# Will this change to a Trainium2 kernel pass its check?

The kernel runs 3 model parts in a row (electra, cnx2, lstm) on the 8 cores of one Trainium2 chip. It is written with Tile and Bass and kept as a source tree under src/, which a build step joins into one file. The check builds it, runs it in the instruction-level simulator with the race detector on, and compares the outputs with a reference. The source before the change passes.

## The change

~~~diff
--- a/src/common/weave.py
+++ b/src/common/weave.py
@@ -31,9 +31,8 @@
             while quanta and name in self.stages:
                 self.step(name)
                 quanta -= 1
-    def race(self, between):
+    def race(self):
         while self.stages:
             for name in reversed([*self.stages]):
-                self.window(name, 5)
-            between()
+                self.step(name)
 
--- a/src/lstm/chain.py
+++ b/src/lstm/chain.py
@@ -7,7 +7,7 @@
 from src.lstm.config import CHUNKS, STEPS
 EMITS = ("cnx2 emit", "electra emit a", "electra emit b")
 def run(env):
-    side = env.side
+    side, projection = env.side, tail.Projection(env)
     side.finish("electra b")
     env.nc.scalar.preload_act_table(ACT.Sigmoid)
     side.finish("lstm prepare")
@@ -24,14 +24,17 @@
         side.go("unpack", 1)
         if i + 1 < STEPS:
             ps = recur.drive(env, i + 1)
+        if i > 0:
+            projection.step(i - 1)
+            for c, (first, steps) in enumerate(CHUNKS):
+                if first + steps == i:
+                    side.add(names[c], tail.tail(env, c, projection.ps))
         side.share(EMITS, 2 if i < 4 else 1)
         warm(env, 1 if any(n in side.stages for n in names) else 6)
-        for name in names:
-            side.window(name, 2)
-        for c, (first, steps) in enumerate(CHUNKS):
-            if first + steps == i + 1:
-                side.add(names[c], tail.tail(env, c))
-    warm(env, 3)
+        side.share(names, 2)
+    warm(env, 6)
+    projection.step(STEPS - 1)
     side.finish(*EMITS)
-    side.race(lambda: warm(env, 4))
+    side.add(names[-1], tail.tail(env, len(CHUNKS) - 1, projection.ps))
+    side.race()
 
--- a/src/lstm/config.py
+++ b/src/lstm/config.py
@@ -15,11 +15,11 @@
     "lstm_b_m": (SPLIT,),
     "lstm_w_mup": (None, SPLIT),
     "lstm_b_mup": (SPLIT,),
-    "lstm_w_mdown": (SPLIT, None),
+    "lstm_w_mdown": (None, SPLIT),
     "lstm_b_mdown": (SPLIT,),
 }
-CHUNKS = ((0, 4), (4, 4), (8, 2), (10, 2))
-BANKS = {"prepare": (5, 6), "gates": (0, 1), "proj": (2, 3), "flip": (4,), "up": (5,), "down": (5, 6), "fold": (4,)}
+CHUNKS = ((0, 4), (4, 4), (8, 3), (11, 1))
+BANKS = {"prepare": (5, 6), "gates": (0, 1), "proj": (2, 3), "flip": (4,), "up": (5,), "down": (6,)}
 def slot(kt):
     j, t = divmod(kt, 3)
     return (2 * j + t, 0) if t < 2 else (2 * j, 1)
--- a/src/lstm/load.py
+++ b/src/lstm/load.py
@@ -26,7 +26,7 @@
     out = by_unit("l_wo", t("l_wo")[:], i["w_o"][:, :])
     up = by_unit("l_up", t("l_up")[:], i["w_mup"][:, :])
     wide = i["w_mdown"][:, :].rearrange("(k p) c -> p k c", p=128)
-    down = [("l_down", t("l_down")[:, m], wide[:, m]) for m in range(3)]
+    down = [("l_down", t("l_down")[:, k : k + 4], wide[:, k : k + 4]) for k in range(0, 24, 4)]
     return {"in": w_in, "small": small, "back": back, "out": out, "up": up, "down": down}
 def clear_pads(env):
     env.nc.gpsimd.memset(env.tile("l_h")[:, WIDE:], 0.0)
--- a/src/lstm/plan.py
+++ b/src/lstm/plan.py
@@ -1,6 +1,6 @@
 from src.common.env import BF16, F32
 from src.common.vectors import rows_plan
-from src.lstm.config import CHUNKS, D, GATES, HT, KT, MINE, OWN, SEQ, STEPS, WIDE, XK
+from src.lstm.config import CHUNKS, GATES, HT, KT, MINE, OWN, SEQ, STEPS, WIDE, XK
 HID = [("lstm_b_mup", 1)]
 PLAN = rows_plan("l_hid", HID, MINE, "c_load", "l_tail")
 PLAN |= {
@@ -13,7 +13,7 @@
     "l_wo": ([128, KT, OWN], BF16, "c_load", "l_tail"),
     "l_bo": ([1, OWN], BF16, "c_load", "l_tail"),
     "l_up": ([128, KT, MINE], BF16, "c_load", "l_tail"),
-    "l_down": ([128, HT, D], BF16, "c_load", "l_tail"),
+    "l_down": ([128, 8 * HT, OWN], BF16, "c_load", "l_tail"),
     "l_bdown": ([1, OWN], BF16, "c_load", "l_tail"),
     "l_g": ([128, OWN], BF16, "c_load", "l_tail"),
     "l_b": ([128, OWN], BF16, "c_load", "l_tail"),
@@ -38,8 +38,7 @@
         f"l_znT_{i}": ([128, 2, n], BF16, "l_recur", "l_tail"),
         f"l_hin_{i}": ([128, KT, n], BF16, "c_fold_1", "l_tail"),
         f"l_hid_{i}": ([128, HT, n], BF16, "l_recur", "l_tail"),
-        f"l_part_{i}": ([n, 8, OWN], BF16, "l_recur", "l_tail"),
-        f"l_got_{i}": ([n, 8, OWN], BF16, "c_fold_1", "l_tail"),
+        f"l_hall_{i}": ([128, 8, HT, n], BF16, "c_fold_1", "l_tail"),
         f"l_y_{i}": ([n, OWN], BF16, "l_recur", "l_tail"),
     }
 PLAN[f"l_rows"] = ([CHUNKS[-1][1] * SEQ, 8, OWN], BF16, "c_fold_1", "l_tail")
--- a/src/lstm/tail.py
+++ b/src/lstm/tail.py
@@ -1,51 +1,33 @@
 from src.common.env import ACT, ALU
 from src.common.norms import inverse_root
-from src.common.pipeline import accumulate
 from src.common.transposes import flip
 from src.common.vectors import column
-from src.common.weave import AWAY
 from src.lstm.config import BANKS, CHUNKS, EPS, HT, KT, OWN, SEQ, slot
 from src.lstm.plan import HID
 def tiles(env, i):
     return lambda name: env.tile(f"l_{name}_{i}")
 def bias_row(env, ps, n, bias):
     env.nc.tensor.matmul(ps, lhsT=env.tile("ones")[0:1, :n], rhs=bias, start=True, stop=False)
-def project(env, i):
-    nc, (first, steps) = env.nc, CHUNKS[i]
-    ps = env.arena.turn(BANKS["proj"], [steps * SEQ, OWN], name="proj")
-    spots = [ps[s * SEQ : (s + 1) * SEQ, :] for s in range(steps)]
-    for out in spots:
+class Projection:
+    def __init__(self, env):
+        self.env, self.ps = env, None
+    def step(self, i):
+        env, nc = self.env, self.env.nc
+        first, steps = next(c for c in CHUNKS if c[0] <= i < sum(c))
+        if i == first:
+            self.ps = env.arena.turn(BANKS["proj"], [steps * SEQ, OWN], name="proj")
+        out = self.ps[(i - first) * SEQ : (i - first + 1) * SEQ, :]
         bias_row(env, out, SEQ, env.tile("l_bo")[:])
-    for kt in range(KT):
-        q, b = slot(kt)
-        for s, out in enumerate(spots):
-            nc.tensor.matmul(out, lhsT=env.tile("l_trail")[:, first + s + 1, q, b, :], rhs=env.tile("l_wo")[:, kt, :], start=False, stop=kt == KT - 1)
-    return ps
-def up(env, i, m):
-    nc, t, n, w, cols = env.nc, tiles(env, i), CHUNKS[i][1] * SEQ, env.tile("l_up"), env.tile("l_hid_cols")
-    ps = env.arena.turn(BANKS["up"], [128, n], name="lup")
-    pairs = [(w[:, kt, m * 128 : (m + 1) * 128], t("hin")[:, kt, :]) for kt in range(KT)]
-    relu = lambda: nc.scalar.activation(t("hid")[:, m, :], ps[:], ACT.Relu, bias=column(env, "l_hid", HID, "lstm_b_mup")[:, m : m + 1])
-    with env.pipes["side"].section(f"up_{i}_{m}") as s:
-        full = s.fill(ps, accumulate(ps[:], pairs), [w, t("hin")])
-        s.run("scalar", relu, [t("hid"), cols], [full], empties=[ps])
-def down(env, i, blocks):
-    nc, t, n, w = env.nc, tiles(env, i), CHUNKS[i][1] * SEQ, env.tile("l_down")
-    with env.pipes["side"].section(f"down_{i}_{blocks[0]}") as s:
-        for c in blocks:
-            ps = env.arena.turn(BANKS["down"], [n, 2, OWN], name="part")
-            pairs = [(t("hid")[:, m, :], w[:, m, c * 2 * OWN : (c + 1) * 2 * OWN]) for m in range(HT)]
-            full = s.fill(ps, accumulate(ps[:].rearrange("p s c -> p (s c)"), pairs), [w, t("hid")])
-            engine, copy = ("vector", nc.vector.tensor_copy) if c % 2 else ("scalar", nc.scalar.copy)
-            s.run(engine, lambda: copy(t("part")[:, 2 * c : 2 * c + 2, :], ps[:]), [t("part")], [full], empties=[ps])
-def tail(env, i):
+        for kt in range(KT):
+            q, b = slot(kt)
+            nc.tensor.matmul(out, lhsT=env.tile("l_trail")[:, i + 1, q, b, :], rhs=env.tile("l_wo")[:, kt, :], start=False, stop=kt == KT - 1)
+def tail(env, i, ps):
     nc, t, (first, steps) = env.nc, tiles(env, i), CHUNKS[i]
     n, rows = steps * SEQ, slice(first * SEQ, (first + steps) * SEQ)
-    ps = project(env, i)
     nc.vector.tensor_tensor(t("z")[:], ps[:], t("res")[:], ALU.add)
     nc.vector.bn_stats(t("stats")[:], t("z")[:])
     env.exchange.gather(t("all_stats")[:], t("stats")[:], "R p c -> S p R c")
-    yield AWAY
+    yield
     small, zn, znT, out = t("small"), t("zn"), t("znT"), t("hin")
     nc.vector.bn_aggr(small[:, 0:2], t("all_stats")[:].rearrange("p r c -> p (r c)"))
     inverse_root(env, small[:, 2:3], small[:, 1:2], EPS)
@@ -56,19 +38,25 @@
     flip(env, znT[0:64, 1:2, :], [t("znb")[:, 128:192]], BANKS["flip"], nc.vector.tensor_copy)
     pairs = [(out[:, 0:8, :], znT[:, 0, :]), (out[:, 8:12, :], znT[0:64, 1, :])]
     env.exchange.send(pairs, out[:], repeat="R (b u) n -> S (R u) b n", sizes={"u": 16})
-    yield AWAY
+    yield
     for m in range(HT):
-        up(env, i, m)
+        ups = env.arena.turn(BANKS["up"], [128, n], name="lup")
+        for kt in range(KT):
+            nc.tensor.matmul(ups[:], lhsT=env.tile("l_up")[:, kt, m * 128 : (m + 1) * 128], rhs=out[:, kt, :], start=kt == 0, stop=kt == KT - 1)
+        nc.scalar.activation(t("hid")[:, m, :], ups[:], ACT.Relu, bias=column(env, "l_hid", HID, "lstm_b_mup")[:, m : m + 1])
+        if n > 32:
+            env.exchange.gather(t("hall")[:, :, m, :], t("hid")[:, m, :], "R p n -> S p R n")
+            yield
+    if n == 32:
+        env.exchange.gather(t("hall")[:], t("hid")[:], "R p m n -> S p R m n")
         yield
-    down(env, i, (0, 1))
-    yield
-    down(env, i, (2, 3))
-    env.exchange.scatter(t("got")[:], t("part")[:], "R p S c -> S p R c")
-    yield AWAY
-    ys = env.arena.turn(BANKS["fold"], [n, OWN], name="lfold")
+    ys = env.arena.turn(BANKS["down"], [n, OWN], name="ldown")
     bias_row(env, ys[:], n, env.tile("l_bdown")[:])
-    for r in range(8):
-        nc.tensor.matmul(ys[:], lhsT=env.tile("ident")[:n, :n], rhs=t("got")[:, r, :], start=False, stop=r == 7)
+    for m in range(HT):
+        for r in range(8):
+            nc.tensor.matmul(ys[:], lhsT=t("hall")[:, r, m, :], rhs=env.tile("l_down")[:, HT * r + m, :], start=False, stop=(m, r) == (HT - 1, 7))
+        if m < HT - 1:
+            yield
     nc.vector.tensor_tensor(t("y")[:], ys[:], t("z")[:], ALU.add)
     if i == len(CHUNKS) - 1:
         env.exchange.gather(env.tile("l_rows")[:], t("y")[:], "R p c -> S p R c")
@@ -76,6 +64,6 @@
         return
     every = env.dram["y2"]
     env.exchange.gather(every[rows, :].rearrange("p (r c) -> p r c", r=8), t("y")[:], "R p c -> S p R c")
-    yield AWAY
+    yield
     nc.sync.dma_start(out=env.outs[2][rows, :], in_=every[rows, :])
 
--- a/src/schedule.py
+++ b/src/schedule.py
@@ -45,8 +45,8 @@
 def open_second_round(env):
     y1 = env.dram["y1"] = env.nc.dram_tensor("y1_rows", [384, 768], BF16)
     y2 = env.dram["y2"] = env.nc.dram_tensor("y2_rows", [384, 1536], BF16)
-    names = ["l_xin_0", "l_xin_1", "l_xin_2", "l_trail", "l_rows", *(f"l_{t}_{i}" for i in range(len(CHUNKS)) for t in ("all_stats", "hin", "got"))]
-    env.exchange.open(len(PIECES) + 1 + 3 + 2 + STEPS + 1 + 4 * len(CHUNKS), [env.tile(n)[:] for n in names] + [env.dram["y0"][:, :], y1[:, :], y2[:, :]], stream="lstm")
+    names = ["l_xin_0", "l_xin_1", "l_xin_2", "l_trail", "l_rows", *(f"l_{t}_{i}" for i in range(len(CHUNKS)) for t in ("all_stats", "hin", "hall"))]
+    env.exchange.open(len(PIECES) + 1 + 3 + 2 + STEPS + 1 + sum(4 if steps == 1 else 6 for _, steps in CHUNKS), [env.tile(n)[:] for n in names] + [env.dram["y0"][:, :], y1[:, :], y2[:, :]], stream="lstm")
 def next_round(env):
     env.exchange.close()
     open_second_round(env)
~~~

## Review

The diff moves the LSTM tail from scatter of partial sums to a gather of hidden units, splits projection per step, and changes banks and window calls. Which files exist under src, so that the placement and exchange code can be found?

~~~text
$ wc -l src/*
    1 src/NAME
  206 src/build.py
   53 src/cnx2/chain.py
   16 src/cnx2/config.py
   21 src/cnx2/conv.py
   26 src/cnx2/emit.py
   20 src/cnx2/fold.py
   36 src/cnx2/load.py
   56 src/cnx2/mlp.py
   42 src/cnx2/plan.py
   17 src/cnx2/window.py
   52 src/common/arena.py
   20 src/common/consts.py
   26 src/common/env.py
   22 src/common/exchange.py
   60 src/common/norms.py
   54 src/common/pipeline.py
   41 src/common/stream.py
    8 src/common/transposes.py
   36 src/common/vectors.py
    9 src/common/views.py
   11 src/common/warm.py
   38 src/common/weave.py
   40 src/electra/attend.py
   56 src/electra/chain.py
   28 src/electra/config.py
   19 src/electra/emit.py
   34 src/electra/load.py
   39 src/electra/plan.py
   39 src/electra/project.py
   58 src/electra/rows.py
   36 src/lstm/chain.py
   25 src/lstm/config.py
   40 src/lstm/load.py
   46 src/lstm/plan.py
   35 src/lstm/recur.py
   80 src/lstm/tail.py
    8 src/main.py
   76 src/schedule.py
 1530 total
~~~

The listing showed the 39 file entries, among them src/common/arena.py, exchange.py, pipeline.py, weave.py and src/lstm/tail.py. How does src/common/arena.py place tiles and PSUM banks, and what makes one user of a bank wait for another?

~~~text
$ cat -n src/common/arena.py | sed -n '1,52p'
1	import concourse.bass as bass
2	from src.common.env import BF16, F32
3	SBUF_BYTES = 207 * 1024
4	BANK_BYTES = 2048
5	BANKS = 8
6	SIZE = {BF16: 2, F32: 4}
7	def width(shape, dtype):
8	    n = SIZE[dtype]
9	    for d in shape[1:]:
10	        n *= d
11	    return -(-n // 32) * 32
12	def lay_out(plan, order):
13	    at = {stage: i for i, stage in enumerate(order)}
14	    placed, offsets = [], {}
15	    for name, (shape, dtype, first, last) in sorted(plan.items(), key=lambda kv: (-width(*kv[1][:2]), kv[0])):
16	        a, b, w = at[first], at[last], width(shape, dtype)
17	        assert a <= b, name
18	        busy = sorted((lo, hi) for lo, hi, c, d in placed if not (d < a or b < c))
19	        spot = 0
20	        for lo, hi in busy:
21	            if spot + w <= lo:
22	                break
23	            spot = max(spot, hi)
24	        offsets[name] = spot
25	        placed.append((spot, spot + w, a, b))
26	        assert spot + w <= SBUF_BYTES, f"{name}: SBUF is full at {spot + w}"
27	    return offsets, max(hi for _, hi, _, _ in placed)
28	class Arena:
29	    def __init__(self, tc, stack, plan, order):
30	        self.plan, self.tiles, self.lasting = plan, {}, {}
31	        self.offsets, self.used = lay_out(plan, order)
32	        self.sbuf = stack.enter_context(tc.tile_pool(name="arena", bufs=1))
33	        self.psum = stack.enter_context(tc.tile_pool(name="banks", bufs=1, space=bass.MemoryType.PSUM))
34	        self.turns = {}
35	    def tile(self, name):
36	        if name not in self.tiles:
37	            shape, dtype, _, _ = self.plan[name]
38	            self.tiles[name] = self.sbuf.tile(list(shape), dtype, name=name, tag=name, offset=self.offsets[name])
39	        return self.tiles[name]
40	    def bank(self, at, shape, dtype=F32, name="bank"):
41	        assert at * BANK_BYTES + width(shape, dtype) <= BANKS * BANK_BYTES
42	        return self.psum.tile(list(shape), dtype, name=f"{name}_{at}", tag=f"{name}_{at}_{self.count()}", offset=at * BANK_BYTES)
43	    def fixed(self, key, at, shape, dtype=F32):
44	        if key not in self.lasting:
45	            self.lasting[key] = self.bank(at, shape, dtype, name=key)
46	        return self.lasting[key]
47	    def count(self):
48	        self.turns["n"] = self.turns.get("n", 0) + 1
49	        return self.turns["n"]
50	    def turn(self, banks, shape, dtype=F32, name="turn"):
51	        k = self.turns[banks] = self.turns.get(banks, -1) + 1
52	        return self.bank(banks[k % len(banks)], shape, dtype, name)
~~~

The listing showed src/common/exchange.py with 22 lines. How are gather, scatter, send and open counted and ordered there, and what count does open take?

~~~text
$ cat -n src/common/exchange.py | sed -n '1,22p'
1	from contextlib import ExitStack
2	from src.common.env import GROUPS
3	class Exchange:
4	    def __init__(self, env):
5	        self.env, self.stack, self.round, self.taken = env, None, None, 0
6	    def open(self, sems, landings, stream=None):
7	        self.stack, self.taken = ExitStack(), 0
8	        self.round = self.stack.enter_context(self.env.tc.collective(replica_groups=GROUPS, shared_outs=landings, sems=sems, stream=stream))
9	    def close(self):
10	        assert self.taken == len(self.round.sems), (self.taken, len(self.round.sems))
11	        self.stack.close()
12	        self.round = None
13	    def send(self, pairs, landing, **pattern):
14	        sem, total = self.round.sems[self.taken], 0
15	        self.taken += 1
16	        for out, in_ in pairs:
17	            total += self.round.remote_dma_broadcast_einops(out, in_, remote_sem=sem, **pattern)
18	        self.round.wait_inc(sem, total, acquire=[landing])
19	    def gather(self, out, in_, pattern, landing=None, **how):
20	        self.send([(out, in_)], out if landing is None else landing, repeat=pattern, **how)
21	    def scatter(self, out, in_, pattern, landing=None, **how):
22	        self.send([(out, in_)], out if landing is None else landing, rearrange=pattern, **how)
~~~

The listing showed src/common/weave.py with 38 lines. What do window, share, step, race, finish and AWAY do with the yielded values there?

~~~text
$ cat -n src/common/weave.py | sed -n '1,38p'
1	DONE, AWAY = object(), object()
2	def run_all(stage):
3	    for _ in stage:
4	        pass
5	class Side:
6	    def __init__(self):
7	        self.stages = {}
8	    def add(self, name, stage):
9	        assert name not in self.stages, name
10	        self.stages[name] = stage
11	    def step(self, name):
12	        got = next(self.stages[name], DONE)
13	        if got is DONE:
14	            del self.stages[name]
15	        return got
16	    def go(self, name, quanta=1):
17	        for _ in range(quanta):
18	            if name not in self.stages:
19	                return
20	            self.step(name)
21	    def window(self, name, quanta):
22	        for _ in range(quanta):
23	            if name not in self.stages or self.step(name) in (AWAY, DONE):
24	                return
25	    def finish(self, *names):
26	        for name in names:
27	            while name in self.stages:
28	                self.step(name)
29	    def share(self, names, quanta):
30	        for name in names:
31	            while quanta and name in self.stages:
32	                self.step(name)
33	                quanta -= 1
34	    def race(self, between):
35	        while self.stages:
36	            for name in reversed([*self.stages]):
37	                self.window(name, 5)
38	            between()
~~~

The listing showed src/lstm/chain.py with 36 lines. In which order does the loop drive recurrence, tails and emits before the change?

~~~text
$ cat -n src/lstm/chain.py | sed -n '1,36p'
1	from src.cnx2 import emit
2	from src.common.env import ACT
3	from src.common.warm import warm
4	from src.electra import emit as e_emit
5	from src.electra.config import SECOND
6	from src.lstm import recur, tail
7	from src.lstm.config import CHUNKS, STEPS
8	EMITS = ("cnx2 emit", "electra emit a", "electra emit b")
9	def run(env):
10	    side = env.side
11	    side.finish("electra b")
12	    env.nc.scalar.preload_act_table(ACT.Sigmoid)
13	    side.finish("lstm prepare")
14	    side.add("cnx2 emit", emit.emit(env))
15	    side.add("electra emit b", e_emit.emit(env, SECOND))
16	    side.add("unpack", emit.unpack(env))
17	    warm(env, 4)
18	    side.go("unpack")
19	    env.stream.advance("l_xin_2")
20	    names = [f"tail {c}" for c in range(len(CHUNKS))]
21	    ps = recur.drive(env, 0)
22	    for i in range(STEPS):
23	        recur.step(env, i, ps)
24	        side.go("unpack", 1)
25	        if i + 1 < STEPS:
26	            ps = recur.drive(env, i + 1)
27	        side.share(EMITS, 2 if i < 4 else 1)
28	        warm(env, 1 if any(n in side.stages for n in names) else 6)
29	        for name in names:
30	            side.window(name, 2)
31	        for c, (first, steps) in enumerate(CHUNKS):
32	            if first + steps == i + 1:
33	                side.add(names[c], tail.tail(env, c))
34	    warm(env, 3)
35	    side.finish(*EMITS)
36	    side.race(lambda: warm(env, 4))
~~~

Those lines showed that arena.turn makes a fresh pool tile at a fixed offset per call, that send takes one semaphore per call, and that close asserts taken equals the number opened. What does the whole old src/lstm/tail.py do with its banks and exchanges?

~~~text
$ cat -n src/lstm/tail.py | sed -n '1,80p'
1	from src.common.env import ACT, ALU
2	from src.common.norms import inverse_root
3	from src.common.pipeline import accumulate
4	from src.common.transposes import flip
5	from src.common.vectors import column
6	from src.common.weave import AWAY
7	from src.lstm.config import BANKS, CHUNKS, EPS, HT, KT, OWN, SEQ, slot
8	from src.lstm.plan import HID
9	def tiles(env, i):
10	    return lambda name: env.tile(f"l_{name}_{i}")
11	def bias_row(env, ps, n, bias):
12	    env.nc.tensor.matmul(ps, lhsT=env.tile("ones")[0:1, :n], rhs=bias, start=True, stop=False)
13	def project(env, i):
14	    nc, (first, steps) = env.nc, CHUNKS[i]
15	    ps = env.arena.turn(BANKS["proj"], [steps * SEQ, OWN], name="proj")
16	    spots = [ps[s * SEQ : (s + 1) * SEQ, :] for s in range(steps)]
17	    for out in spots:
18	        bias_row(env, out, SEQ, env.tile("l_bo")[:])
19	    for kt in range(KT):
20	        q, b = slot(kt)
21	        for s, out in enumerate(spots):
22	            nc.tensor.matmul(out, lhsT=env.tile("l_trail")[:, first + s + 1, q, b, :], rhs=env.tile("l_wo")[:, kt, :], start=False, stop=kt == KT - 1)
23	    return ps
24	def up(env, i, m):
25	    nc, t, n, w, cols = env.nc, tiles(env, i), CHUNKS[i][1] * SEQ, env.tile("l_up"), env.tile("l_hid_cols")
26	    ps = env.arena.turn(BANKS["up"], [128, n], name="lup")
27	    pairs = [(w[:, kt, m * 128 : (m + 1) * 128], t("hin")[:, kt, :]) for kt in range(KT)]
28	    relu = lambda: nc.scalar.activation(t("hid")[:, m, :], ps[:], ACT.Relu, bias=column(env, "l_hid", HID, "lstm_b_mup")[:, m : m + 1])
29	    with env.pipes["side"].section(f"up_{i}_{m}") as s:
30	        full = s.fill(ps, accumulate(ps[:], pairs), [w, t("hin")])
31	        s.run("scalar", relu, [t("hid"), cols], [full], empties=[ps])
32	def down(env, i, blocks):
33	    nc, t, n, w = env.nc, tiles(env, i), CHUNKS[i][1] * SEQ, env.tile("l_down")
34	    with env.pipes["side"].section(f"down_{i}_{blocks[0]}") as s:
35	        for c in blocks:
36	            ps = env.arena.turn(BANKS["down"], [n, 2, OWN], name="part")
37	            pairs = [(t("hid")[:, m, :], w[:, m, c * 2 * OWN : (c + 1) * 2 * OWN]) for m in range(HT)]
38	            full = s.fill(ps, accumulate(ps[:].rearrange("p s c -> p (s c)"), pairs), [w, t("hid")])
39	            engine, copy = ("vector", nc.vector.tensor_copy) if c % 2 else ("scalar", nc.scalar.copy)
40	            s.run(engine, lambda: copy(t("part")[:, 2 * c : 2 * c + 2, :], ps[:]), [t("part")], [full], empties=[ps])
41	def tail(env, i):
42	    nc, t, (first, steps) = env.nc, tiles(env, i), CHUNKS[i]
43	    n, rows = steps * SEQ, slice(first * SEQ, (first + steps) * SEQ)
44	    ps = project(env, i)
45	    nc.vector.tensor_tensor(t("z")[:], ps[:], t("res")[:], ALU.add)
46	    nc.vector.bn_stats(t("stats")[:], t("z")[:])
47	    env.exchange.gather(t("all_stats")[:], t("stats")[:], "R p c -> S p R c")
48	    yield AWAY
49	    small, zn, znT, out = t("small"), t("zn"), t("znT"), t("hin")
50	    nc.vector.bn_aggr(small[:, 0:2], t("all_stats")[:].rearrange("p r c -> p (r c)"))
51	    inverse_root(env, small[:, 2:3], small[:, 1:2], EPS)
52	    nc.vector.tensor_scalar(zn[:], t("z")[:], small[:, 0:1], small[:, 2:3], op0=ALU.subtract, op1=ALU.mult)
53	    nc.vector.tensor_tensor(zn[:], zn[:], env.tile("l_g")[:n, :], ALU.mult)
54	    nc.vector.tensor_tensor(t("znb")[:], zn[:], env.tile("l_b")[:n, :], ALU.add)
55	    flip(env, znT[:, 0:1, :], [t("znb")[:, 0:128]], BANKS["flip"], nc.vector.tensor_copy)
56	    flip(env, znT[0:64, 1:2, :], [t("znb")[:, 128:192]], BANKS["flip"], nc.vector.tensor_copy)
57	    pairs = [(out[:, 0:8, :], znT[:, 0, :]), (out[:, 8:12, :], znT[0:64, 1, :])]
58	    env.exchange.send(pairs, out[:], repeat="R (b u) n -> S (R u) b n", sizes={"u": 16})
59	    yield AWAY
60	    for m in range(HT):
61	        up(env, i, m)
62	        yield
63	    down(env, i, (0, 1))
64	    yield
65	    down(env, i, (2, 3))
66	    env.exchange.scatter(t("got")[:], t("part")[:], "R p S c -> S p R c")
67	    yield AWAY
68	    ys = env.arena.turn(BANKS["fold"], [n, OWN], name="lfold")
69	    bias_row(env, ys[:], n, env.tile("l_bdown")[:])
70	    for r in range(8):
71	        nc.tensor.matmul(ys[:], lhsT=env.tile("ident")[:n, :n], rhs=t("got")[:, r, :], start=False, stop=r == 7)
72	    nc.vector.tensor_tensor(t("y")[:], ys[:], t("z")[:], ALU.add)
73	    if i == len(CHUNKS) - 1:
74	        env.exchange.gather(env.tile("l_rows")[:], t("y")[:], "R p c -> S p R c")
75	        nc.sync.dma_start(out=env.outs[2][rows, :].rearrange("p (r c) -> p r c", r=8), in_=env.tile("l_rows")[:])
76	        return
77	    every = env.dram["y2"]
78	    env.exchange.gather(every[rows, :].rearrange("p (r c) -> p r c", r=8), t("y")[:], "R p c -> S p R c")
79	    yield AWAY
80	    nc.sync.dma_start(out=env.outs[2][rows, :], in_=every[rows, :])
~~~

The old tail used pipe sections for up and down and 4 exchanges per chunk, while the new one uses plain matmuls and 6 or 4. Hazards to decide: semaphore counts, bank sharing, SBUF placement, loads and order. How does src/schedule.py order stages and open the rounds?

~~~text
$ cat -n src/schedule.py | sed -n '1,76p'
1	from src.cnx2 import chain as c_chain
2	from src.cnx2 import load as c_load
3	from src.cnx2 import mlp as c_mlp
4	from src.cnx2.config import PIECES, SHARDS as C_SHARDS
5	from src.cnx2.plan import PLAN as C_PLAN, STAGES as C_STAGES
6	from src.common import consts
7	from src.common.arena import Arena
8	from src.common.env import BF16
9	from src.common.exchange import Exchange
10	from src.common.pipeline import Pipeline
11	from src.common.stream import LIMIT, Stream
12	from src.common.warm import warm
13	from src.common.weave import Side
14	from src.electra import chain as e_chain
15	from src.electra import load as e_load
16	from src.electra import project as e_project
17	from src.electra.config import SHARDS as E_SHARDS
18	from src.electra.plan import PLAN as E_PLAN
19	from src.lstm import chain as l_chain
20	from src.lstm import load as l_load
21	from src.lstm import recur as l_recur
22	from src.lstm.config import CHUNKS, SHARDS as L_SHARDS, STEPS
23	from src.lstm.plan import PLAN as L_PLAN, STAGES as L_STAGES
24	SHARDS = E_SHARDS | C_SHARDS | L_SHARDS
25	ORDER = ["start", "c_load", "e_project", "e_attend_a", "e_rows_a", *C_STAGES, *L_STAGES, "end"]
26	PLAN = consts.PLAN | E_PLAN | C_PLAN | L_PLAN
27	LATE = {"e_attend_b": "c_up_0", "e_rows_b": "c_emit", "e_emit_a": "l_recur", "e_emit_b": "l_recur", "c_emit_": "l_recur"}
28	def settle(plan):
29	    early = {"e_attend_b": "e_rows_a", "e_rows_b": "e_rows_a", "e_emit_a": "c_conv_0", "e_emit_b": "c_conv_0", "c_emit": "c_fold_1"}
30	    return {name: (shape, dtype, early.get(first, first), LATE.get(last, last)) for name, (shape, dtype, first, last) in plan.items()}
31	def plan_loads(env):
32	    ll = l_load.loads(env)
33	    small, now = e_load.loads(env)
34	    env.stream.vectors(small + c_load.vector_loads(env))
35	    env.stream.vectors_later = {"e_got_a": ll["small"]}
36	    env.stream.load(now)
37	    rest = c_load.loads(env, 0) + c_load.loads(env, 1) + ll["in"] + ll["back"] + ll["out"] + ll["up"] + ll["down"]
38	    sizes = {"e_got_a": 3.6, "c_edges": 1.2, "c_hall_0_2": 0.6, "c_sizes_0": 0.5, "c_got_0_2": 1.3, "c_hall_1_2": 0.8, "c_sizes_1": 0.5}
39	    env.stream.plan({key: (mb * 1e6, LIMIT) for key, mb in sizes.items()} | {"l_xin_2": (0, 300_000)}, rest)
40	def open_first_round(env):
41	    y0 = env.dram["y0"] = env.nc.dram_tensor("y0_rows", [640, 512], BF16)
42	    names = ["e_got_a", "c_edges", "e_got_b", "c_sizes_0", "c_sizes_1"]
43	    names += [f"c_{t}_{b}_{p}" for t in ("hall", "got") for b in range(2) for p in range(len(PIECES))]
44	    env.exchange.open(3 + 2 * (2 * len(PIECES) + 1) + 2, [env.tile(n)[:] for n in names] + [y0[:, :]])
45	def open_second_round(env):
46	    y1 = env.dram["y1"] = env.nc.dram_tensor("y1_rows", [384, 768], BF16)
47	    y2 = env.dram["y2"] = env.nc.dram_tensor("y2_rows", [384, 1536], BF16)
48	    names = ["l_xin_0", "l_xin_1", "l_xin_2", "l_trail", "l_rows", *(f"l_{t}_{i}" for i in range(len(CHUNKS)) for t in ("all_stats", "hin", "got"))]
49	    env.exchange.open(len(PIECES) + 1 + 3 + 2 + STEPS + 1 + 4 * len(CHUNKS), [env.tile(n)[:] for n in names] + [env.dram["y0"][:, :], y1[:, :], y2[:, :]], stream="lstm")
50	def next_round(env):
51	    env.exchange.close()
52	    open_second_round(env)
53	    l_recur.share_first(env)
54	def run(env, stack):
55	    nc, tc = env.nc, env.tc
56	    env.arena = Arena(tc, stack, settle(PLAN), ORDER)
57	    print("SBUF bytes per partition:", env.arena.used)
58	    env.exchange, env.stream, env.side = Exchange(env), Stream(env), Side()
59	    env.next_round = lambda: next_round(env)
60	    env.pipes = {name: Pipeline(env, name) for name in ("chain", "side")}
61	    with tc.manual_schedule():
62	        e_load.first(env)
63	        consts.make(env)
64	        warm(env, 11)
65	        env.ranks = {"sync": nc.sync.partition_id(), "vector": nc.vector.partition_id(), "gpsimd": nc.gpsimd.partition_id()}
66	        e_project.set_ones(env)
67	        c_load.edges(env)
68	        c_mlp.clear_edges(env)
69	        l_load.clear_pads(env)
70	        open_first_round(env)
71	        plan_loads(env)
72	        e_chain.run(env)
73	        c_chain.run(env)
74	        env.side.add("lstm prepare", l_load.prepare(env))
75	        l_chain.run(env)
76	        env.exchange.close()
~~~

It showed the second round opened with 4 semaphores per chunk, the order of stages, and manual scheduling. How does src/lstm/load.py fill res and l_down, and does it depend on the chunk sizes that the change sets?

~~~text
$ cat -n src/lstm/load.py | sed -n '1,40p'
1	import concourse.bass as bass
2	from src.common import vectors
3	from src.common.env import ALU
4	from src.lstm.config import BANKS, D, GATES, GROUPS, KT, OWN, SEQ, WIDE, XK
5	from src.lstm.plan import HID
6	def mine(env, weight, gate=0):
7	    return weight[:, bass.ds(env.ranks["sync"] * OWN + gate * D, OWN)]
8	def by_unit(name, tile, weight):
9	    rows = weight.rearrange("(r k u) c -> k r u c", r=8, k=KT)
10	    return [(name, tile[:, k], rows[k]) for k in range(KT)]
11	def loads(env):
12	    i = {n.removeprefix("lstm_"): v for n, v in env.ins.items() if n.startswith("lstm_")}
13	    t, at = env.tile, bass.ds(env.ranks["gpsimd"] * OWN, OWN)
14	    w_in = []
15	    for g in range(GATES):
16	        for name, lo in (("l_in", 0), ("l_in2", 768)):
17	            w_in.append((name, t(name)[:, :, g, :], mine(env, i["w_in"][lo : lo + 768, :], g).rearrange("(k p) c -> p k c", p=128)))
18	    small = [("l_bin", t("l_bin")[:], i["b_in"][:].rearrange("(g c) -> g c", c=D).unsqueeze(0)[:, :, at])]
19	    for name, source in (("l_h", "h0"), ("l_c0", "c0")):
20	        for j in range(GROUPS):
21	            small.append((name, t(name)[j * SEQ : (j + 1) * SEQ, :WIDE], i[source][:, j * WIDE : (j + 1) * WIDE]))
22	    small += vectors.loads(env, "l_hid", HID)
23	    small += [(a, t(a)[:], i[b][:].unsqueeze(0)) for a, b in (("l_bo", "b_o"), ("l_bdown", "b_mdown"))]
24	    small += [(a, t(a)[:], i[b][:].unsqueeze(0).broadcast_to([128, OWN])) for a, b in (("l_g", "g_m"), ("l_b", "b_m"))]
25	    back = [load for g in range(GATES) for load in by_unit("l_back", t("l_back")[:, :, g, :], mine(env, i["w_back"][:, :], g))]
26	    out = by_unit("l_wo", t("l_wo")[:], i["w_o"][:, :])
27	    up = by_unit("l_up", t("l_up")[:], i["w_mup"][:, :])
28	    wide = i["w_mdown"][:, :].rearrange("(k p) c -> p k c", p=128)
29	    down = [("l_down", t("l_down")[:, m], wide[:, m]) for m in range(3)]
30	    return {"in": w_in, "small": small, "back": back, "out": out, "up": up, "down": down}
31	def clear_pads(env):
32	    env.nc.gpsimd.memset(env.tile("l_h")[:, WIDE:], 0.0)
33	def prepare(env):
34	    nc = env.nc
35	    vectors.turn(env, "l_hid", BANKS["prepare"])
36	    nc.vector.tensor_copy(env.tile("l_gc")[:, 1], env.tile("l_c0")[:])
37	    yield
38	    for k in range(XK):
39	        nc.vector.tensor_tensor(env.tile("l_in")[:, k], env.tile("l_in")[:, k], env.tile("l_in2")[:, k], ALU.add)
40	        yield
~~~

The load code has l_res not filled there, and w_mdown reads as 128-row groups whose new count is 24. What are SEQ, HT, slot and the banks in src/lstm/config.py?

~~~text
$ cat -n src/lstm/config.py | sed -n '1,25p'
1	D, GATES, SEQ, STEPS, OWN = 1536, 4, 32, 12, 192
2	GROUPS, WIDE, SLIM = 4, 48, 16
3	KT = 12
4	XK = 6
5	HIDDEN, MINE = 3072, 384
6	HT = MINE // 128
7	EPS = 1e-5
8	SPLIT = ("core_a", "core_b", "hbm")
9	SHARDS = {
10	    "lstm_h0": (None, SPLIT),
11	    "lstm_c0": (None, SPLIT),
12	    "lstm_w_o": (None, SPLIT),
13	    "lstm_b_o": (SPLIT,),
14	    "lstm_g_m": (SPLIT,),
15	    "lstm_b_m": (SPLIT,),
16	    "lstm_w_mup": (None, SPLIT),
17	    "lstm_b_mup": (SPLIT,),
18	    "lstm_w_mdown": (SPLIT, None),
19	    "lstm_b_mdown": (SPLIT,),
20	}
21	CHUNKS = ((0, 4), (4, 4), (8, 2), (10, 2))
22	BANKS = {"prepare": (5, 6), "gates": (0, 1), "proj": (2, 3), "flip": (4,), "up": (5,), "down": (5, 6), "fold": (4,)}
23	def slot(kt):
24	    j, t = divmod(kt, 3)
25	    return (2 * j + t, 0) if t < 2 else (2 * j, 1)
~~~

The config gave SEQ 32 and HT 3, so single-step chunks alone have n of 32, and chunk terms are 6, 6, 6 and 4 for the new counts. The loads of l_down change from 3 pieces to 6. How does src/common/stream.py split them and what ensures that they are all issued?

~~~text
$ cat -n src/common/stream.py | sed -n '1,41p'
1	RING = 12
2	LIMIT = 4_000_000
3	def size(ap):
4	    n = 2
5	    for d in ap.shape:
6	        n *= d
7	    return n
8	class Stream:
9	    def __init__(self, env):
10	        self.env, self.groups, self.vectors_later = env, {}, {}
11	        self.rings = [[env.tc.alloc_semaphore(f"stream_{k}_{n}") for n in range(RING)] for k in range(2)]
12	        self.turn = 0
13	    def load(self, loads, after=None, limit=LIMIT):
14	        nc, ring = self.env.nc, self.rings[self.turn % 2]
15	        self.turn += 1
16	        if after is not None:
17	            nc.sync.keepalive_nop([nc.sync.lower_ap(after)])
18	        sizes = [size(out) for _, out, _ in loads]
19	        done, over = {}, 0
20	        with self.env.tc.tile_critical(name=f"stream_{self.turn}", done=done):
21	            for n, (name, out, in_) in enumerate(loads):
22	                while over < n and (sum(sizes[over : n + 1]) > limit or n - over >= RING):
23	                    nc.sync.wait_ge(ring[over % RING], 16 * (over // RING + 1))
24	                    over += 1
25	                nc.sync.dma_start(out=out, in_=in_).then_inc(ring[n % RING], 16)
26	                done.setdefault((ring[n % RING], 16 * (n // RING + 1)), []).append(self.env.tile(name)[:])
27	    def vectors(self, loads):
28	        for _, out, in_ in loads:
29	            self.env.nc.gpsimd.dma_start(out=out, in_=in_)
30	    def plan(self, groups, loads):
31	        at = 0
32	        for k, (key, (total, limit)) in enumerate(groups.items()):
33	            first = at
34	            while at < len(loads) and (k == len(groups) - 1 or sum(size(out) for _, out, _ in loads[first : at + 1]) <= total):
35	                at += 1
36	            self.groups[key] = (loads[first:at], limit)
37	    def advance(self, key):
38	        self.vectors(self.vectors_later.pop(key, ()))
39	        loads, limit = self.groups.pop(key, ((), 0))
40	        if loads:
41	            self.load(loads, self.env.tile(key)[:], limit)
~~~

The plan for l_down keeps the same bytes, with 6 loads that each keep their own semaphore value. How does src/cnx2/emit.py fill the residual tiles and l_x for chunk sizes of 3 and 1?

~~~text
$ cat -n src/cnx2/emit.py | sed -n '1,26p'
1	import concourse.bass as bass
2	from src.cnx2.config import CT, OWN, PIECES
3	from src.common.transposes import flip
4	from src.lstm.config import CHUNKS, OWN as UNITS, SEQ
5	def hand_over(env, p):
6	    at = slice(PIECES[p][0], PIECES[p][-1] + 1)
7	    env.exchange.gather(env.tile(f"l_xin_{p}")[:], env.tile("c_y")[:, at, :], "R p k c -> S p R k c")
8	def unpack(env):
9	    x = env.tile("l_x")[:].rearrange("p k (r c) -> p k r c", c=OWN)
10	    for r in range(8):
11	        for p, piece in enumerate(PIECES):
12	            env.nc.vector.tensor_copy(x[:, piece[0] : piece[-1] + 1, r, :], env.tile(f"l_xin_{p}")[:, r])
13	        yield
14	def emit(env):
15	    nc, y, rows, every = env.nc, env.tile("c_y"), env.tile("c_rows"), env.dram["y1"]
16	    flip(env, rows[:].rearrange("p (k c) -> p k c", c=128), [y[:, k, :] for k in range(CT)], (5, 6), nc.scalar.copy)
17	    yield
18	    spots = every[:, :].rearrange("(r p) c -> r p c", p=OWN)
19	    for lo in range(0, OWN, 16):
20	        env.exchange.gather(spots[:, lo : lo + 16, :], rows[lo : lo + 16, :], "R p c -> S R p c", landing=every[:, :])
21	        yield
22	    nc.sync.dma_start(out=env.outs[1][:, :], in_=every[:, :])
23	    cols = bass.ds(env.ranks["sync"] % 4 * UNITS, UNITS)
24	    for i, (first, steps) in enumerate(CHUNKS):
25	        nc.sync.dma_start(out=env.tile(f"l_res_{i}")[:], in_=every[first * SEQ : (first + steps) * SEQ, cols])
26	    yield
~~~

The emit lines fill every residual by row ranges of CHUNKS, so 96 and 32 rows fit. Still open: exact SBUF placement and the banks of the electra emit stages. Does the changed kernel pass?

## Verdict

1. The change spreads the projection over steps, gathers hidden units (hall) instead of scattering partial sums, and moves the down sum to bank 6 across yields.
2. Semaphores: send takes one per call and close asserts the count. Chunks of 3 or 4 steps use stats, hin, 3 hall, y = 6; the one-step chunk uses 2+1+1 = 4. The new sum in open agrees.
3. The risk that weighs most is an open sum in bank 6 (old: sections closed within a step). share serves the older tail first: tail 0 ends at i=8, tail 1 enters race after its step 7 with its sum open. In round 1 tail 1 closes it; tail 3 opens bank 6 in round 4 and closes it in round 6, before tail 2 opens it later in round 6. No sums overlap.
4. Banks 2 and 3, taken in turn: chunk 2 takes chunk 0's bank at i=9, after tail 0 read it at i=4; chunk 3 takes chunk 1's bank after tail 1 read it at i=8.
5. w_mdown holds 24 row groups; HT*r+m matches hall. Load semaphores cover six pieces. CHUNKS sizes the residuals.
6. hall is acquired per slice in the chunks of 3 or 4 steps, whole in the one-step chunk, and declared at opening.
7. Open: SBUF placement and the banks of electra emit. Weighed as small.

Forecast: passes.

## The check

~~~text
tile_stack_electra_cnx2_lstm.py: 37 modules, 1351 lines
Relative error of output 0 in the simulator: 2.749e-03
Relative error of output 1 in the simulator: 4.247e-03
Relative error of output 2 in the simulator: 5.148e-03
1 passed
~~~

## What the pass rests on

The changed kernel passed, with relative errors from 2.749e-03 to 5.148e-03, but the output did not show why; the choice examined is the order of tails in race, which keeps two open sums out of bank 6. What do the docs say of a tile slot taken again while its former tile has later accesses?

~~~text
$ grep -rnE '(waiting for|tile) slot|released? (when|after|before|once|at)|use.after.release|offset=|overlap(s|ping) .*tile' docs
(library or docs, not printed)
~~~

The grep pointed to docs/trainium-docs/programming-models/02-tile.md lines 48 to 65 on tile offsets, and said that Tile adds waits there. What becomes of a tile with an offset whose bytes a later tile has written, when the first is written or read again?

~~~text
$ cat -n docs/trainium-docs/programming-models/02-tile.md | sed -n '44,98p'
(library or docs, not printed)
~~~

How a lost tile fails is asked of the docs at the same time. For the edits, which exact lines of src/common/weave.py now hold the order in race after the change?

~~~text
$ cat -n src/common/weave.py | sed -n '25,38p'
25	    def finish(self, *names):
26	        for name in names:
27	            while name in self.stages:
28	                self.step(name)
29	    def share(self, names, quanta):
30	        for name in names:
31	            while quanta and name in self.stages:
32	                self.step(name)
33	                quanta -= 1
34	    def race(self):
35	        while self.stages:
36	            for name in reversed([*self.stages]):
37	                self.step(name)
~~~

The docs page 02-tile.md says that Tile holds back the first write of a tile placed with offset= until after the last use of every tile written earlier on the same bytes, and weave.py lines 34 to 37 show the reversed order. Does stepping the oldest tail first in race make two open sums of bank 6 wait on each other?

Reversed order in race makes tail 3, of one step, close its down sum in bank 6 (its step 6) just before tail 2 opens its own (also step 6, in round 6). Stepping the oldest first, tail 2 takes bank 6 while the sum of tail 3, opened in round 4, still lacks its last matmuls and the add that reads it. The first matmul of tail 2 must wait for that last use, the add; the last matmuls of tail 3, which the add needs, stand behind it in the order of the tensor engine. The build should find this cycle and refuse the kernel.

~~~diff
--- a/src/common/weave.py
+++ b/src/common/weave.py
@@ -33,6 +33,6 @@
                 quanta -= 1
     def race(self):
         while self.stages:
-            for name in reversed([*self.stages]):
+            for name in [*self.stages]:
                 self.step(name)
 
~~~

Deadlock at the build: Tile's scheduler reports the tensor engine waiting for a tile slot of ldown in bank 6, held by the other tail's unfinished sum; the eight cores do not run.

~~~text
tile_stack_electra_cnx2_lstm.py: 37 modules, 1351 lines
E   concourse.bass_interp.DeadlockException: Deadlock detected!
E   Tile ldown_6_3745 (needed by I-3746, InstMatmult from src/lstm/tail.py:10) is waiting for a slot of tag 'ldown_6_145' of pool 'banks' (bufs=1); live tiles on the bytes of that tag's free slots: ldown_6_3711.
E   If tiles on the same bytes must be live at the same time, give one of them other bytes, for example with offset= or a larger ring window.
Core 0 deadlocked waiting for tile slot ldown_6_3745 (space=PSUM, bytes=262144, tag=Some("ldown_6_145_banks_98")) in I-3746
(cores stuck: [0]; every core's waits and its program are in check.log)
1 failed
~~~

## Why

In src/lstm/tail.py the changed down sum, tile ldown, stays open in bank 6 across yields. By the step count, race in src/common/weave.py closes tail 3's sum just before tail 2 opens its own, and the changed kernel passed. With reversed taken out, the build deadlocked: ldown_6_3745, needed by a matmul of tail.py line 10, waited for a slot while ldown_6_3711 was live on its bytes. The message names no tails; by the step count they are likely 2 and 3, tail 3's last matmuls and add coming after that matmul. The runs do not isolate semaphore counts, projection or SBUF placement.

In these runs the down sums held where each had its last use issued before the next down sum on its bank opened; the build failed where one opened while another there was unfinished.

Read before the verdict: src/common/arena.py:1-52, src/common/exchange.py:1-22, src/common/weave.py:1-38, src/lstm/chain.py:1-36, src/lstm/tail.py:1-80, src/schedule.py:1-76, src/lstm/load.py:1-40, src/lstm/config.py:1-25, src/common/stream.py:1-41, src/cnx2/emit.py:1-26.
